# Will this change to a Trainium2 kernel pass its check?

The kernel runs 3 model parts in a row (glmedge, zamba, falcon3) on the 8 cores of one Trainium2 chip. It is written with Tile and Bass and kept as a source tree under src/, which a build step joins into one file. The check builds it, runs it in the instruction-level simulator with the race detector on, and compares the outputs with a reference. The source before the change passes.

## The change

~~~diff
--- a/src/common/kernel.py
+++ b/src/common/kernel.py
@@ -1,6 +1,7 @@
 from src.common.arena import Arena
 from src.common.consts import Consts
 from src.common.exchange import Exchange
+from src.common.pipeline import Pipeline
 from src.common.root import Root
 from src.common.stream import Stream
 from src.common.tables import Tables
@@ -16,6 +17,7 @@
         self.root = Root(self)
         self.tables = Tables(self.nc)
         self.stream = Stream(self)
+        self.pipe = Pipeline(self)
         self.loom.stream = Side(self.stream.flow(), 26000)
         self.vectors = Vectors(self)
         self.early_rank = self.nc.gpsimd.partition_id()
--- /dev/null
+++ b/src/common/pipeline.py
@@ -0,0 +1,27 @@
+class Pipeline:
+    def __init__(self, k):
+        self.k, self.nc, self.turn = k, k.nc, 0
+        self.filled, self.by_act, self.by_dve = (k.tc.alloc_semaphore(f"pipe_{name}") for name in ("filled", "by_act", "by_dve"))
+    def piece(self, products, used, evacuate=None):
+        self.turn += 1
+        done = {}
+        with self.k.tc.tile_critical(name=f"pipe_{self.turn}", done=done) as section:
+            for bank, stationary, moving, first, last in products:
+                matmul = self.nc.tensor.matmul(bank, stationary, moving, start=first, stop=last)
+            matmul.then_inc(self.filled, 1)
+            done[self.filled, 1] = used
+            if evacuate:
+                done |= evacuate()
+        self.k.stream.mark = section.name
+    def act(self, emit):
+        self.nc.scalar.wait_ge(self.filled, 1)
+        emit().then_inc(self.by_act, 1)
+    def dve(self, emit, after_act=0):
+        self.nc.vector.wait_ge(self.filled, 1)
+        if after_act:
+            self.nc.vector.wait_ge(self.by_act, after_act)
+        emit().then_inc(self.by_dve, 1)
+    def copy_out(self, on_dve, out, bank, finished):
+        (self.dve if on_dve else self.act)(lambda: (self.nc.vector.tensor_copy if on_dve else self.nc.scalar.copy)(out, bank))
+        return {(self.by_dve if on_dve else self.by_act, 1): finished}
+
--- a/src/common/stream.py
+++ b/src/common/stream.py
@@ -23,7 +23,7 @@
         _, tile, pieces, run = self.queue.popleft()
         section = self.load(tile, *pieces, run=run)
         if self.mark:
-            self.k.tc.add_manual_dep(section, self.mark.ins.name, BEHIND, reason="the stream follows PE")
+            self.k.tc.add_manual_dep(section, self.mark, BEHIND, reason="the stream follows PE")
         return sum(dst.nbytes() for dst, _ in pieces)
     def flow(self):
         while True:
@@ -51,6 +51,8 @@
     def __getitem__(self, at):
         n, columns = at if isinstance(at, tuple) else (at, slice(None))
         return self.tiles[n // self.each][:, n % self.each, columns]
+    def tiles_of(self, first, last):
+        return self.tiles[first // self.each : -(-last // self.each)]
 def in_turn(*each):
     for loads in zip(*each):
         yield from loads
--- a/src/common/tables.py
+++ b/src/common/tables.py
@@ -3,17 +3,17 @@
 class Tables:
     def __init__(self, nc):
         self.nc, self.loaded = nc, None
-    def _use(self, name):
+    def use(self, name):
         if self.loaded != name:
             self.nc.scalar.preload_act_table_set(name)
             self.loaded = name
     def exp(self, out, in_, **how):
-        self._use(LOG_EXP)
+        self.use(LOG_EXP)
         self.nc.scalar.activation(out, in_, ACT.Exp, **how)
     def log(self, out, in_, **how):
-        self._use(LOG_EXP)
+        self.use(LOG_EXP)
         self.nc.scalar.activation(out, in_, ACT.Ln, **how)
     def silu(self, out, in_, **how):
-        self._use(SILU)
+        self.use(SILU)
         self.nc.scalar.activation(out, in_, ACT.Silu, **how)
 
--- a/src/glmedge/mlp.py
+++ b/src/glmedge/mlp.py
@@ -1,30 +1,43 @@
 from src.common.exchange import sums
 from src.common.norms import rstd_of_parts
 from src.common.residual import PARTIAL
+from src.common.tables import SILU as SILU_SET
 from src.common.transposes import turn
-from src.common.types import ALU, BF16, CORES, KT, OWN, P, TILES, WIDTH
+from src.common.types import ACT, ALU, BF16, CORES, KT, OWN, P, TILES, WIDTH
 from src.glmedge.config import EPS, HIDDEN
 from src.glmedge.plan import FACTORS, HID, HID_T, SILU
 HALF, BLOCKS = HIDDEN // 2, HIDDEN // P
+EACH = 4
 def factor(k, g, i):
     yield k.exchange.left(("b", i))
     g.factor[i] = g.stat(i, place=FACTORS)
     rstd_of_parts(k, g.factor[i][:], sums(k.exchange.b[i][:]), WIDTH, EPS)
 def gate_up(k, g, i, halves):
-    nc = k.nc
-    banks = [[k.arena.main(2 * half + n, "gate_up") for n in range(2)] for half in halves]
-    for n in range(KT):
-        x = k.exchange.operand(i, n)
-        for half, bank in zip(halves, banks):
-            at = slice(half * HALF, half * HALF + HALF)
-            for to, w in zip(bank, (g.gate, g.up)):
-                k.stream.mark = nc.tensor.matmul(to[:, :HALF], x, w[n, at], start=n == 0, stop=n == KT - 1)
-        yield 2 * HALF * len(halves)
-    for half, (gate, up) in zip(halves, banks):
-        silu = k.arena.tile(SILU, [P, HALF], BF16, "silu", half)
-        k.tables.silu(silu[:], gate[:, :HALF], scale=g.factor[i][:])
-        hid = g.hid[i, half] = k.arena.tile(HID, [P, HALF], BF16, "hid", half)
-        nc.vector.scalar_tensor_tensor(hid[:], up[:, :HALF], g.factor[i][:], silu[:], ALU.mult, ALU.mult)
+    nc, pipe, factor = k.nc, k.pipe, g.factor[i]
+    banks = {half: [k.arena.main(2 * half + n, "gate_up") for n in range(2)] for half in halves}
+    silu = {half: k.arena.tile(SILU, [P, HALF], BF16, "silu", half) for half in halves}
+    for half in halves:
+        g.hid[i, half] = k.arena.tile(HID, [P, HALF], BF16, "hid", half)
+    def evacuate():
+        for count, half in enumerate(halves, 1):
+            gate, up = banks[half]
+            pipe.act(lambda: nc.scalar.activation(silu[half][:], gate[:, :HALF], ACT.Silu, scale=factor[:]))
+            out = g.hid[i, half][:]
+            pipe.dve(lambda: nc.vector.scalar_tensor_tensor(out, up[:, :HALF], factor[:], silu[half][:], ALU.mult, ALU.mult), after_act=count)
+        finished = [factor, *(t for half in halves for t in (*banks[half], silu[half], g.hid[i, half]))]
+        return {(pipe.by_act, len(halves)): [], (pipe.by_dve, len(halves)): finished}
+    for first in range(0, KT, EACH):
+        products = [
+            (bank[:, :HALF], k.exchange.operand(i, n), w[n, slice(half * HALF, half * HALF + HALF)], n == 0, n == KT - 1)
+            for n in range(first, first + EACH) for half in halves for bank, w in zip(banks[half], (g.gate, g.up))
+        ]
+        used = [k.exchange.b[i], *(t for w in (g.gate, g.up) for t in w.tiles_of(first, first + EACH))]
+        if first + EACH < KT:
+            pipe.piece(products, used + [bank for half in halves for bank in banks[half]])
+        else:
+            k.tables.use(SILU_SET)
+            pipe.piece(products, used, evacuate)
+        yield 2 * HALF * len(halves) * EACH
 def turn_hidden(k, g, i, half):
     if half == 0:
         g.hid_t[i] = k.arena.tile(HID_T, [P, BLOCKS, P], BF16, "hid_t", i)
@@ -34,15 +47,14 @@
     (k.nc.scalar.copy if half else k.nc.vector.tensor_copy)(to, bank[:, : BLOCKS // 2, :])
     yield HALF
 def down(k, g, i):
-    nc = k.nc
+    pipe, hid_t = k.pipe, g.hid_t[i]
     partial = k.arena.tile(PARTIAL, [P, CORES, OWN + 2], BF16, "partial", i)
     for c in range(4):
         bank = k.arena.main(2 + c % 2 if c < 2 or i == TILES - 1 else c % 2, "down")
-        for m in range(BLOCKS):
-            w = g.down[m, slice(512 * c, 512 * c + 512)]
-            k.stream.mark = nc.tensor.matmul(bank[:], g.hid_t[i][:, m, :], w, start=m == 0, stop=m == BLOCKS - 1)
-            yield 512
-        copy = nc.vector.tensor_copy if c % 2 else nc.scalar.copy
-        copy(partial[:, 2 * c : 2 * c + 2, :OWN], bank[:].rearrange("p (s c) -> p s c", s=2))
+        out = partial[:, 2 * c : 2 * c + 2, :OWN]
+        products = [(bank[:], hid_t[:, m, :], g.down[m, slice(512 * c, 512 * c + 512)], m == 0, m == BLOCKS - 1) for m in range(BLOCKS)]
+        evacuate = lambda: pipe.copy_out(c % 2, out, bank[:].rearrange("p (s c) -> p s c", s=2), [bank, partial])
+        pipe.piece(products, [hid_t, *g.down.tiles], evacuate)
+        yield 512 * BLOCKS
     k.exchange.scatter(("a", i), k.exchange.a[i][:, :, :OWN], partial[:, :, :OWN])
 
--- a/src/glmedge/qkv.py
+++ b/src/glmedge/qkv.py
@@ -7,7 +7,7 @@
         x = k.exchange.operand(i, n)
         for at, w in ((slice(0, 256), g.wq), (slice(256, 384), g.wk), (slice(384, 512), g.wv)):
             first, last = n == 0 and at.start == 0, n == KT - 1 and at.stop == 512
-            k.stream.mark = nc.tensor.matmul(bank[:, at], x, w[n], start=first, stop=last, skip_group_check=True)
+            k.stream.mark = nc.tensor.matmul(bank[:, at], x, w[n], start=first, stop=last, skip_group_check=True).ins.name
         yield 512
     g.qk[i] = k.arena.tile(QK, [P, 384], F32, "qk", i)
     nc.scalar.activation(g.qk[i][:], bank[:, :384], ACT.Copy, scale=g.factor[i][:])
--- a/src/glmedge/wo.py
+++ b/src/glmedge/wo.py
@@ -5,7 +5,7 @@
     bank = k.arena.wide("wo") if side else k.arena.pair("wo")[0]
     for n in range(KT):
         mixed = k.exchange.a[i][:, n // 2, n % 2 * P : n % 2 * P + P]
-        k.stream.mark = nc.tensor.matmul(bank[:, :OWN], mixed, g.wo[n], start=n == 0, stop=n == KT - 1)
+        k.stream.mark = nc.tensor.matmul(bank[:, :OWN], mixed, g.wo[n], start=n == 0, stop=n == KT - 1).ins.name
         if not side:
             yield OWN
     rounded = k.arena.tile(ROUNDED, [P, OWN], BF16, "x1_bf16", i)
--- a/src/zamba/inproj.py
+++ b/src/zamba/inproj.py
@@ -27,10 +27,10 @@
     bank = z.u_bank[i][1]
     z.steps[i] = bank[:, P : P + HEADS]
     for n in range(KT):
-        k.stream.mark = nc.tensor.matmul(z.steps[i], k.exchange.operand(i, n), z.wdt[:, n, :], start=n == 0, stop=n == KT - 1)
+        k.stream.mark = nc.tensor.matmul(z.steps[i], k.exchange.operand(i, n), z.wdt[:, n, :], start=n == 0, stop=n == KT - 1).ins.name
         yield 50
     for n in range(KT):
-        k.stream.mark = nc.tensor.matmul(bank[:, :P], z.wbc[:, n, :], k.exchange.operand(i, n), start=n == 0, stop=n == KT - 1)
+        k.stream.mark = nc.tensor.matmul(bank[:, :P], z.wbc[:, n, :], k.exchange.operand(i, n), start=n == 0, stop=n == KT - 1).ins.name
         yield P
     to_tokens(k, z, i, z.row[i], slice(TILES_U - 1, TILES_U))
 def project_values(k, z, i, tiles):
@@ -39,7 +39,7 @@
         for n in range(KT):
             w = z.wval[n, m * P : m * P + P]
             to = bank[:, m * P : m * P + P]
-            k.stream.mark = k.nc.tensor.matmul(to, w, k.exchange.operand(i, n), start=n == 0, stop=n == KT - 1)
+            k.stream.mark = k.nc.tensor.matmul(to, w, k.exchange.operand(i, n), start=n == 0, stop=n == KT - 1).ins.name
             yield P
     if m == TILES_U - 2:
         to_tokens(k, z, i, z.row[i], slice(0, TILES_U - 1))
@@ -47,7 +47,7 @@
     bank = k.arena.main(2, "z")
     for n in range(KT):
         to = bank[:, :CHANNELS]
-        k.stream.mark = k.nc.tensor.matmul(to, k.exchange.operand(i, n), z.wz[n], start=n == 0, stop=n == KT - 1)
+        k.stream.mark = k.nc.tensor.matmul(to, k.exchange.operand(i, n), z.wz[n], start=n == 0, stop=n == KT - 1).ins.name
         yield CHANNELS
     z.silu_z[i] = k.arena.tile(SILU_Z, [P, CHANNELS], BF16, "silu_z", i)
     k.tables.silu(z.silu_z[i][:], bank[:, :CHANNELS], scale=z.factor[i][:])
--- a/src/zamba/out.py
+++ b/src/zamba/out.py
@@ -20,7 +20,7 @@
         bank, copy = k.arena.main(2 + c % 2, "zout"), (nc.vector.tensor_copy if c % 2 else nc.scalar.copy)
         for m in range(4):
             w = z.wo[m, slice(512 * c, 512 * c + 512)]
-            k.stream.mark = nc.tensor.matmul(bank[:], mix_t[:, m, :], w, start=m == 0, stop=m == 3)
+            k.stream.mark = nc.tensor.matmul(bank[:], mix_t[:, m, :], w, start=m == 0, stop=m == 3).ins.name
             yield 512
         copy(partial[:, 2 * c : 2 * c + 2, :OWN], bank[:].rearrange("p (s c) -> p s c", s=2))
     k.exchange.scatter(("a", i), k.exchange.a[i][:], partial[:])
~~~

## Review

The diff moves gate_up and down in src/glmedge/mlp.py into tile_critical sections with manual semaphores and a done map. The first question, from the names in the diff: where are gate_up, down, turn_hidden, factor, SILU, HID, HID_T and FACTORS placed and called in src/, and with which halves?

~~~text
$ grep -rnE 'gate_up|mlp\.|down\(|turn_hidden|factor\(|\bSILU\b|\bHID\b|HID_T|FACTORS|tile_critical|stream\.mark|\.mark\b' src
src/schedule.py:41:        yield from mlp.factor(k, g, 2)
src/schedule.py:45:    first, second = Side(mlp.factor(k, g, 0)), Side(mlp.factor(k, g, 1))
src/schedule.py:48:    loom.weave(mlp.gate_up(k, g, 0, (0, 1)), second, last)
src/schedule.py:57:            loom.weave(mlp.gate_up(k, g, i + 1, (0,)), keys_0, *sides)
src/schedule.py:65:        loom.weave(mlp.turn_hidden(k, g, i, 0))
src/schedule.py:66:        loom.weave(mlp.turn_hidden(k, g, i, 1))
src/schedule.py:67:        loom.weave(mlp.down(k, g, i), *sides)
src/schedule.py:70:            loom.weave(mlp.gate_up(k, g, i + 1, (1,)), keys_0, *sides)
src/common/arena.py:5:    "gate_up": 49152,
src/common/stream.py:12:        self.mark = None
src/common/stream.py:16:        with self.k.tc.tile_critical(name=f"load_{self.turn}", done={(sem, 16 * len(pieces)): [tile]}) as section:
src/common/stream.py:25:        if self.mark:
src/common/stream.py:26:            self.k.tc.add_manual_dep(section, self.mark.ins.name, BEHIND, reason="the stream follows PE")
src/common/tables.py:2:LOG_EXP, SILU = "natural_log_exp_and_others", "silu_and_others"
src/common/tables.py:17:        self._use(SILU)
src/zamba/inproj.py:30:        k.stream.mark = nc.tensor.matmul(z.steps[i], k.exchange.operand(i, n), z.wdt[:, n, :], start=n == 0, stop=n == KT - 1)
src/zamba/inproj.py:33:        k.stream.mark = nc.tensor.matmul(bank[:, :P], z.wbc[:, n, :], k.exchange.operand(i, n), start=n == 0, stop=n == KT - 1)
src/zamba/inproj.py:42:            k.stream.mark = k.nc.tensor.matmul(to, w, k.exchange.operand(i, n), start=n == 0, stop=n == KT - 1)
src/zamba/inproj.py:50:        k.stream.mark = k.nc.tensor.matmul(to, k.exchange.operand(i, n), z.wz[n], start=n == 0, stop=n == KT - 1)
src/zamba/out.py:23:            k.stream.mark = nc.tensor.matmul(bank[:], mix_t[:, m, :], w, start=m == 0, stop=m == 3)
src/glmedge/prologue.py:8:        factor(k, g, i)
src/glmedge/prologue.py:24:        factor(k, g, i)
src/glmedge/prologue.py:25:def factor(k, g, i):
src/glmedge/mlp.py:7:from src.glmedge.plan import FACTORS, HID, HID_T, SILU
src/glmedge/mlp.py:9:def factor(k, g, i):
src/glmedge/mlp.py:11:    g.factor[i] = g.stat(i, place=FACTORS)
src/glmedge/mlp.py:13:def gate_up(k, g, i, halves):
src/glmedge/mlp.py:15:    banks = [[k.arena.main(2 * half + n, "gate_up") for n in range(2)] for half in halves]
src/glmedge/mlp.py:21:                k.stream.mark = nc.tensor.matmul(to[:, :HALF], x, w[n, at], start=n == 0, stop=n == KT - 1)
src/glmedge/mlp.py:24:        silu = k.arena.tile(SILU, [P, HALF], BF16, "silu", half)
src/glmedge/mlp.py:26:        hid = g.hid[i, half] = k.arena.tile(HID, [P, HALF], BF16, "hid", half)
src/glmedge/mlp.py:28:def turn_hidden(k, g, i, half):
src/glmedge/mlp.py:30:        g.hid_t[i] = k.arena.tile(HID_T, [P, BLOCKS, P], BF16, "hid_t", i)
src/glmedge/mlp.py:36:def down(k, g, i):
src/glmedge/mlp.py:43:            k.stream.mark = nc.tensor.matmul(bank[:], g.hid_t[i][:, m, :], w, start=m == 0, stop=m == BLOCKS - 1)
src/glmedge/plan.py:7:WO, GATE, UP, DOWN = Place("wo", 0), Place("gate_up", 0), Place("gate_up", 24576), Place("down", 0)
src/glmedge/plan.py:10:STATS, FACTORS = Place("temp_b", 14080, 32, 16), Place("const", 4064, 32, TILES)
src/glmedge/plan.py:14:SILU, HID, HID_T = Place("temp_a", 0, 768, 2), Place("temp_a", 1536, 768, 2), Place("temp_a", 3072, 1536, 2)
src/glmedge/wo.py:8:        k.stream.mark = nc.tensor.matmul(bank[:, :OWN], mixed, g.wo[n], start=n == 0, stop=n == KT - 1)
src/glmedge/qkv.py:10:            k.stream.mark = nc.tensor.matmul(bank[:, at], x, w[n], start=first, stop=last, skip_group_check=True)
(41 lines in all)
~~~

The grep gave the placements in src/glmedge/plan.py and the calls in src/schedule.py: gate_up with (0, 1), (0,) and (1,), down at line 67. Hazards to check: SILU and HID have two slots for two halves, banks are reused between down and gate_up, and the done map may cover too few tiles. What order does src/schedule.py give around lines 36 to 75, and which sides weave in?

~~~text
$ cat -n src/schedule.py | sed -n '1,80p'
1	from concourse import mybir
2	from src.common.weave import Side, drain
3	from src.falcon3 import chain as falcon3_chain, keys, rope as falcon3_rope
4	from src.falcon3.plan import Falcon3
5	from src.glmedge import attention, finish as glmedge_finish, mlp, prologue, qkv, wo
6	from src.glmedge.plan import Glmedge
7	from src.zamba import chain, finish as zamba_finish, inproj, out
8	from src.zamba.plan import Zamba
9	ENGINES = {getattr(mybir.EngineType, name) for name in ("PE", "Activation", "DVE", "Pool", "SP")}
10	def loads(k, g, z, f):
11	    g.load_first()
12	    g.load_rest()
13	    for layer in (g, z, f):
14	        layer.load_vectors()
15	def attention_part(k, g):
16	    loom, due = k.loom, k.exchange.due
17	    loom.weave(prologue.first_norm(k, g, 0))
18	    attend = []
19	    for i in range(3):
20	        norm = Side(prologue.first_norm(k, g, i + 1) if i < 2 else iter(()))
21	        loom.weave(qkv.project(k, g, i), norm, *attend)
22	        drain(norm)
23	        if i == 0:
24	            g.load_own()
25	            k.vectors.load()
26	        attend.append(Side(attention.attend(k, g, i)))
27	    loom.until(lambda: attend[1].done, *attend)
28	    loom.reach(due["a", 0], *attend)
29	    k.vectors.turn()
30	    loom.weave(wo.attention_out(k, g, 0), attend[2])
31	    norm = Side(wo.second_norm(k, g, 0))
32	    loom.until(lambda: norm.done, norm, attend[2])
33	    loom.reach(due["a", 1], attend[2])
34	    loom.weave(wo.attention_out(k, g, 1), attend[2])
35	    norm = Side(wo.second_norm(k, g, 1))
36	    loom.until(lambda: norm.done and attend[2].done, norm, attend[2])
37	    def last_tile():
38	        yield k.exchange.left(("a", 2))
39	        yield from wo.attention_out(k, g, 2, side=True)
40	        yield from wo.second_norm(k, g, 2)
41	        yield from mlp.factor(k, g, 2)
42	    return Side(last_tile())
43	def mlp_part(k, g, z, f, last):
44	    loom = k.loom
45	    first, second = Side(mlp.factor(k, g, 0)), Side(mlp.factor(k, g, 1))
46	    loom.until(lambda: first.done, first, last)
47	    k.stream.need("gate and up")
48	    loom.weave(mlp.gate_up(k, g, 0, (0, 1)), second, last)
49	    k.read_rank()
50	    z.load_weights()
51	    loom.until(lambda: last.done and second.done, second, last)
52	    z.make_constants()
53	    f.make_constants()
54	    sides, keys_0 = [], Side(keys.turn_keys(k, f, 0), 8000)
55	    for i in range(3):
56	        if i < 2:
57	            loom.weave(mlp.gate_up(k, g, i + 1, (0,)), keys_0, *sides)
58	        else:
59	            drain(keys_0)
60	            z.start()
61	            loom.until(lambda: 0 in z.row, *sides)
62	            k.stream.need("states")
63	            loom.weave(inproj.project_steps_and_states(k, z, 0), *sides)
64	        k.stream.need("down")
65	        loom.weave(mlp.turn_hidden(k, g, i, 0))
66	        loom.weave(mlp.turn_hidden(k, g, i, 1))
67	        loom.weave(mlp.down(k, g, i), *sides)
68	        sides.append(Side(finished(k, g, z, i), 3000 if i < 2 else 0))
69	        if i < 2:
70	            loom.weave(mlp.gate_up(k, g, i + 1, (1,)), keys_0, *sides)
71	    return sides
72	def finished(k, g, z, i):
73	    end = glmedge_finish.finish(k, g, i)
74	    while i not in g.x2:
75	        yield next(end)
76	    after = next(end, 0)
77	    yield k.exchange.left(("b", i)) + (8000, 9000, 5000)[i]
78	    yield from inproj.factors(k, z, i)
79	    if after:
80	        yield 1000
~~~

The grep shows the stream already using tile_critical with a done map at src/common/stream.py line 16, and the diff changes the manual dependency at line 26 to take self.mark, which the new pieces set to a section name. How does the stream take its semaphores, which engine issues its loads, and what are tiles and each in the weight class that tiles_of slices?

~~~text
$ cat -n src/common/stream.py | sed -n '1,60p'
1	from collections import deque
2	from concourse import mybir
3	from src.common.arena import Place
4	from src.common.types import BF16, P
5	DEPTH, RUN = 16, 512
6	RATE = 190.0
7	BEHIND = mybir.DependencyInfo(mybir.DependencyClass.Sync, mybir.DependencyReason.DATA)
8	class Stream:
9	    def __init__(self, k):
10	        self.k, self.turn, self.queue = k, 0, deque()
11	        self.ring = [k.tc.alloc_semaphore(f"stream_{n}") for n in range(DEPTH)]
12	        self.mark = None
13	    def load(self, tile, *pieces, run=RUN):
14	        sem = self.ring[self.turn % DEPTH]
15	        self.turn += 1
16	        with self.k.tc.tile_critical(name=f"load_{self.turn}", done={(sem, 16 * len(pieces)): [tile]}) as section:
17	            for dst, src in pieces:
18	                self.k.nc.sync.dma_start(dst, src, max_dma_last_dim=run).then_inc(sem, 16)
19	        return section
20	    def add(self, label, tile, *pieces, run=RUN):
21	        self.queue.append((label, tile, pieces, run))
22	    def _next(self):
23	        _, tile, pieces, run = self.queue.popleft()
24	        section = self.load(tile, *pieces, run=run)
25	        if self.mark:
26	            self.k.tc.add_manual_dep(section, self.mark.ins.name, BEHIND, reason="the stream follows PE")
27	        return sum(dst.nbytes() for dst, _ in pieces)
28	    def flow(self):
29	        while True:
30	            yield self._next() / RATE if self.queue else 500
31	    def need(self, label):
32	        while any(one[0] == label for one in self.queue):
33	            self._next()
34	class Weight:
35	    VIEWS = {"tile": "(n p) c -> p n c", "run": "(p n) c -> p n c", "pair": "(r p j) c -> p r j c"}
36	    def __init__(self, k, place, name, rows, columns, each, order="tile"):
37	        self.k, self.each, self.order, self.tiles = k, each, order, []
38	        for first in range(0, rows // P, each):
39	            at = Place(place.region, place.offset + first * columns * 2)
40	            self.tiles.append(k.arena.tile(at, [P, each, columns], BF16, f"{name}_{first}"))
41	    def loads(self, source):
42	        pairs = self.order == "pair"
43	        view = source.rearrange(self.VIEWS[self.order], p=P, **({"j": 2} if pairs else {}))
44	        step = self.each // 2 if pairs else self.each
45	        for i, tile in enumerate(self.tiles):
46	            to = tile[:].rearrange("p (r j) c -> p r j c", j=2) if pairs else tile[:]
47	            yield tile, (to, view[:, i * step : i * step + step])
48	    def add(self, label, source):
49	        for tile, piece in self.loads(source):
50	            self.k.stream.add(label, tile, piece)
51	    def __getitem__(self, at):
52	        n, columns = at if isinstance(at, tuple) else (at, slice(None))
53	        return self.tiles[n // self.each][:, n % self.each, columns]
54	def in_turn(*each):
55	    for loads in zip(*each):
56	        yield from loads
~~~

The grep and the diff show that gate_up and down take banks from arena.main and tiles from arena.tile; the region sizes begin at src/common/arena.py line 5. How does the arena place a tile, and map main(n), pair and wide onto banks?

~~~text
$ cat -n src/common/arena.py | sed -n '1,80p'
1	from typing import NamedTuple
2	from concourse.bass import MemoryType
3	from src.common.types import BF16, F32, P
4	REGIONS = {
5	    "gate_up": 49152,
6	    "down": 24576,
7	    "qkv": 16384,
8	    "wo": 8192,
9	    "zin": 37120,
10	    "ring_a": 3 * 4128,
11	    "ring_b": 3 * 4128,
12	    "small_x": 1024,
13	    "const": 4288,
14	    "resid": 6784,
15	    "partial": 2 * 4128,
16	    "temp_a": 9216,
17	    "temp_b": 23072,
18	}
19	BANK = 2048
20	class Place(NamedTuple):
21	    region: str
22	    offset: int
23	    size: int = 0
24	    copies: int = 1
25	    def at(self, i):
26	        return START[self.region] + self.offset + (i % self.copies) * self.size
27	def starts():
28	    at, out = 0, {}
29	    for name, size in REGIONS.items():
30	        assert size % 32 == 0, name
31	        out[name] = at
32	        at += size
33	    return out
34	START = starts()
35	class Arena:
36	    MAIN, SIDE, SINGLE = (0, 2), (4,), (6, 7)
37	    def __init__(self, tc, stack):
38	        self.sbuf = stack.enter_context(tc.sbuf_pool(name="arena", bufs=1))
39	        self.psum = stack.enter_context(tc.psum_pool(name="banks", bufs=1))
40	        self.turn = {self.MAIN: 0, self.SIDE: 0, self.SINGLE: 0}
41	    def tile(self, place, shape, dtype, name, i=0):
42	        width = 4 if dtype == F32 else 2
43	        for n in shape[1:]:
44	            width *= n
45	        end = place.offset + (place.size * place.copies if place.size else width)
46	        assert end <= REGIONS[place.region] and (not place.size or width <= place.size), (name, end, width)
47	        return self.sbuf.tile(list(shape), dtype, name=f"{name}_{i}", offset=place.at(i))
48	    def _banks(self, name, slots, size, dtype):
49	        self.turn[slots] += 1
50	        at = slots[(self.turn[slots] - 1) % len(slots)] * BANK
51	        return self.psum.tile([P, size // (4 if dtype == F32 else 2)], dtype, name=name, offset=at)
52	    def pair(self, name):
53	        self.turn[self.MAIN] += 1
54	        at = self.MAIN[(self.turn[self.MAIN] - 1) % len(self.MAIN)]
55	        return [self.psum.tile([P, 512], F32, name=f"{name}_{n}", offset=(at + n) * BANK) for n in range(2)]
56	    def main(self, n, name):
57	        return self.psum.tile([P, 512], F32, name=name, offset=n * BANK)
58	    def wide(self, name):
59	        return self._banks(name, self.SIDE, 2 * BANK, F32)
60	    def single(self, name, dtype=F32):
61	        return self._banks(name, self.SINGLE, BANK, dtype)
~~~

Before the change, src/common/stream.py line 26 took a matmul name. Open: hid slot reuse, since schedule.py line 57 runs gate_up for i+1 before turn_hidden at lines 65 and 66, while plan.py line 14 gives two HID slots. What does turn_hidden read in mlp.py, and where does the old tail of gate_up allocate?

~~~text
$ cat -n src/glmedge/mlp.py | sed -n '1,50p'
1	from src.common.exchange import sums
2	from src.common.norms import rstd_of_parts
3	from src.common.residual import PARTIAL
4	from src.common.transposes import turn
5	from src.common.types import ALU, BF16, CORES, KT, OWN, P, TILES, WIDTH
6	from src.glmedge.config import EPS, HIDDEN
7	from src.glmedge.plan import FACTORS, HID, HID_T, SILU
8	HALF, BLOCKS = HIDDEN // 2, HIDDEN // P
9	def factor(k, g, i):
10	    yield k.exchange.left(("b", i))
11	    g.factor[i] = g.stat(i, place=FACTORS)
12	    rstd_of_parts(k, g.factor[i][:], sums(k.exchange.b[i][:]), WIDTH, EPS)
13	def gate_up(k, g, i, halves):
14	    nc = k.nc
15	    banks = [[k.arena.main(2 * half + n, "gate_up") for n in range(2)] for half in halves]
16	    for n in range(KT):
17	        x = k.exchange.operand(i, n)
18	        for half, bank in zip(halves, banks):
19	            at = slice(half * HALF, half * HALF + HALF)
20	            for to, w in zip(bank, (g.gate, g.up)):
21	                k.stream.mark = nc.tensor.matmul(to[:, :HALF], x, w[n, at], start=n == 0, stop=n == KT - 1)
22	        yield 2 * HALF * len(halves)
23	    for half, (gate, up) in zip(halves, banks):
24	        silu = k.arena.tile(SILU, [P, HALF], BF16, "silu", half)
25	        k.tables.silu(silu[:], gate[:, :HALF], scale=g.factor[i][:])
26	        hid = g.hid[i, half] = k.arena.tile(HID, [P, HALF], BF16, "hid", half)
27	        nc.vector.scalar_tensor_tensor(hid[:], up[:, :HALF], g.factor[i][:], silu[:], ALU.mult, ALU.mult)
28	def turn_hidden(k, g, i, half):
29	    if half == 0:
30	        g.hid_t[i] = k.arena.tile(HID_T, [P, BLOCKS, P], BF16, "hid_t", i)
31	    bank = k.arena.single("hid_t", BF16)[:].rearrange("p (n f) -> p n f", n=8)
32	    turn(k.nc, k.consts, bank, [g.hid[i, half][:, m * P : m * P + P] for m in range(BLOCKS // 2)])
33	    to = g.hid_t[i][:, half * BLOCKS // 2 : (half + 1) * BLOCKS // 2, :]
34	    (k.nc.scalar.copy if half else k.nc.vector.tensor_copy)(to, bank[:, : BLOCKS // 2, :])
35	    yield HALF
36	def down(k, g, i):
37	    nc = k.nc
38	    partial = k.arena.tile(PARTIAL, [P, CORES, OWN + 2], BF16, "partial", i)
39	    for c in range(4):
40	        bank = k.arena.main(2 + c % 2 if c < 2 or i == TILES - 1 else c % 2, "down")
41	        for m in range(BLOCKS):
42	            w = g.down[m, slice(512 * c, 512 * c + 512)]
43	            k.stream.mark = nc.tensor.matmul(bank[:], g.hid_t[i][:, m, :], w, start=m == 0, stop=m == BLOCKS - 1)
44	            yield 512
45	        copy = nc.vector.tensor_copy if c % 2 else nc.scalar.copy
46	        copy(partial[:, 2 * c : 2 * c + 2, :OWN], bank[:].rearrange("p (s c) -> p s c", s=2))
47	    k.exchange.scatter(("a", i), k.exchange.a[i][:, :, :OWN], partial[:, :, :OWN])
~~~

The tail of gate_up allocates silu and hid after its last yield, and turn_hidden reads g.hid[i, half] later; the change moves the allocations before the first matmul. Since src/schedule.py line 57 runs that gate_up ahead of lines 65 and 66, the decider is loom.weave: when does it run what stands after the last yield?

~~~text
$ grep -rnE '.*' src/common/weave.py
1:COLUMNS_PER_NS = 1.5
2:class Side:
3:    def __init__(self, steps, wait=0):
4:        self.steps, self.wait, self.done = steps, wait, False
5:    def pass_time(self, ns):
6:        self.wait -= ns
7:        while not self.done and self.wait <= 0:
8:            wait = next(self.steps, None)
9:            self.done, self.wait = wait is None, wait or 0
10:    def drain(self):
11:        for _ in self.steps:
12:            pass
13:        self.done = True
14:def drain(*sides):
15:    for side in sides:
16:        side.drain()
17:class Loom:
18:    def __init__(self):
19:        self.clock, self.stream = 0, None
20:    def _pass_time(self, ns, sides):
21:        self.clock += ns
22:        for side in sides:
23:            side.pass_time(ns)
24:    def weave(self, main, *sides):
25:        for columns in main:
26:            ns = columns / COLUMNS_PER_NS
27:            self._pass_time(ns, sides)
28:            self.stream.pass_time(ns)
29:    def until(self, ready, *sides):
30:        while not ready():
31:            self._pass_time(250, sides)
32:    def reach(self, time, *sides):
33:        self.until(lambda: self.clock >= time, *sides)
~~~

src/common/weave.py lines 24 to 28 exhaust the generator, so gate_up(1, (0,)) emits its hid write before turn_hidden(0, 0) reads hid[0, 0] in the same slot of plan.py line 14. The decider is whether a whole section waits for that slot and whether the scheduler may move turn_hidden ahead: what do the docs say on tile_critical and priority?

~~~text
$ grep -rnE 'tile_critical|[Pp]rogram order|deadlock|in.order|out.of.order|priority' docs
(library or docs, not printed)
~~~

The grep pointed to docs/trainium-docs/programming-models/02-tile.md, which describes instruction order, critical sections and the done map. Does a section wait as a whole, on which engines, and how do tiles missing from done or the section's semaphores get treated?

~~~text
$ cat -n docs/trainium-docs/programming-models/02-tile.md | sed -n '78,157p'
(library or docs, not printed)
~~~

Lines 110 to 157 say that Tile preserves dependencies and not traced order, that with done= it orders a body instruction behind earlier work on its tensors, with special cases listed there, and that listed values count from section entry. Still open is a slot whose old reader, turn_hidden, is traced later. What do the numbered items after line 157 demand of pool tiles and order?

~~~text
$ cat -n docs/trainium-docs/programming-models/02-tile.md | sed -n '158,216p'
(library or docs, not printed)
~~~

The numbered items at lines 168 to 180 list what the kernel itself has to take care of. Lines 184 and 206 say that inside a manual_schedule region a listed engine keeps written order, and that the build ends in a deadlock when the slot one instruction waits for is freed by nothing but another instruction written further down for its own engine. schedule.py line 9 lists five engines in ENGINES. Does src/ wrap the traced kernel in manual_schedule with that list?

~~~text
$ grep -rnE 'manual_schedule|ENGINES|issue_after|no_sync_barrier|reuse_waits|TileContext|def turn\b|matmul\(.*transpose|tensor\.transpose' src
src/schedule.py:9:ENGINES = {getattr(mybir.EngineType, name) for name in ("PE", "Activation", "DVE", "Pool", "SP")}
src/schedule.py:119:    with k.tc.manual_schedule(engines=ENGINES):
src/common/transposes.py:1:def turn(nc, consts, bank, blocks):
src/common/transposes.py:4:        nc.tensor.transpose(bank[:columns, n, :rows], block, consts.ident[:rows, :rows])
src/common/vectors.py:34:    def turn(self):
~~~

The grep shows manual_schedule(engines=ENGINES) at src/schedule.py line 119 and the PE transpose of turn at src/common/transposes.py line 4. If the region holds mlp_part, PE keeps the written order, in which gate_up(1, (0,)) stands before turn_hidden(0, 0). What does the block after line 119 of src/schedule.py contain?

~~~text
$ cat -n src/schedule.py | sed -n '81,140p'
81	        yield from end
82	def zamba_part(k, g, z, f, sides):
83	    loom = k.loom
84	    turned = Side(keys.turn_keys(k, f, 1))
85	    ends, before = [turned], None
86	    def first_output():
87	        yield from zamba_finish.finish(k, z, 0, g.x2[0])
88	        yield 3000
89	        while not turned.done:
90	            yield 500
91	        falcon3_rope.spread_zero(k, f)
92	        yield from falcon3_chain.decode(k, f, z.x3[0])
93	    for i in range(3):
94	        rest = sides + ends
95	        if i:
96	            loom.until(lambda: i in z.row, *rest)
97	            loom.weave(inproj.project_steps_and_states(k, z, i), *filter(None, [before]), *rest)
98	        first = Side(chain.decays_and_links(k, z, i))
99	        k.stream.need("values")
100	        loom.weave(inproj.project_values(k, z, i, (0, 1)), *filter(None, [before]), first, *rest)
101	        if before:
102	            loom.until(lambda: before.done, before, first, *rest)
103	            k.stream.need("out")
104	            loom.weave(out.project_out(k, z, i - 1), first, *rest)
105	            ends.append(Side(first_output() if i == 1 else zamba_finish.finish(k, z, i - 1, g.x2[i - 1])))
106	            rest = sides + ends
107	        loom.weave(inproj.project_values(k, z, i, (2, 3)), first, *rest)
108	        before = Side(chain.values_and_mix(k, z, i))
109	        k.stream.need("gate")
110	        loom.weave(inproj.project_gate(k, z, i), first, before, *rest)
111	        loom.until(lambda: first.done, first, before, *rest)
112	    loom.until(lambda: before.done, before, *ends)
113	    loom.weave(out.project_out(k, z, 2), *ends)
114	    k.root.store()
115	    ends.append(Side(zamba_finish.finish(k, z, 2, g.x2[2])))
116	    loom.until(lambda: all(side.done for side in sides + ends), *sides, *ends)
117	def run(k):
118	    g, z, f = Glmedge(k), Zamba(k), Falcon3(k)
119	    with k.tc.manual_schedule(engines=ENGINES):
120	        loads(k, g, z, f)
121	        sides = mlp_part(k, g, z, f, attention_part(k, g))
122	        f.load_weights()
123	        zamba_part(k, g, z, f, sides)
~~~

src/schedule.py lines 119 to 123 put mlp_part inside the region, so PE keeps gate_up(1, (0,)) ahead of turn_hidden(0, 0). Still open is whether the scheduler holds a whole section, PE matmuls included, until each pool slot of its tiles is free. What do the library lines on critical sections, slots and the deadlock message show?

~~~text
$ grep -rnE 'Deadlock detected|critical.*(slot|alloc|unit|whole|schedul)|(slot|unit|whole|schedul).*critical|manual_schedule.*(section|critical)|as (one|a) (unit|instruction)' lib/concourse
(library or docs, not printed)
~~~

The last grep did not show whether a section is held whole until its pool slots are free; it showed a slot report built into the deadlock message in lib/concourse/tile_scheduler.py near line 145, and that point stays open. Does the check refuse the order in which gate_up(1, (0,)) needs the hid slot that a later PE transpose frees?

## Verdict

1. The change puts gate_up's last four n values, the ACT silu and the DVE hid write in one tile_critical section.
2. plan.py line 14 gives HID two slots, chosen by half (arena.py lines 25 and 47). So hid[1, 0] takes the bytes of hid[0, 0].
3. schedule.py lines 57 and 65 write gate_up(1, (0,)) before turn_hidden(0, 0), whose PE transposes read hid[0, 0] (mlp.py line 32, transposes.py line 4).
4. Before, the DVE write at mlp.py line 27 alone needed that slot. PE could finish its matmuls, go on to the transposes and free it.
5. Lines 119 to 121 of schedule.py keep PE in written order. Now PE's matmuls belong to the section that writes hid[1, 0]. If the scheduler holds the section until its slots are free, the section waits for transposes that stand behind it on PE: a cycle. That holding is likely but was not read; waits per instruction alone would let it pass.
6. Counts: filled rises by 1 per section, by_act and by_dve by the listed values; the documentation counts from section entry. In gate_up's last section ACT waits for filled, and DVE for filled and by_act; in down's sections the one copying engine waits for filled. This closes the semaphore hazard.
7. Banks 0 to 3, weights, silu, factor, hid_t and partial stand in done at the value after their last use in the body. This closes early release.
8. Point 5 weighs most and likely ends in a refused build.

Forecast: deadlock.

## The check

~~~text
tile_stack_glmedge_zamba_falcon3.py: 48 modules, 1550 lines
E   concourse.bass_interp.DeadlockException: Deadlock detected!
E   Tile hid_0_985 (needed by I-3957, InstRemoteWaitInc from src/common/pipeline.py:8) is waiting for a slot of tag 'offset=182080 bytes=768 bufs=1 align_bytes=32' of pool 'arena' (bufs=1); all of that tag's slots are held by hid_0_804.
E   If the tiles on a line above must be live at the same time, raise bufs= for their tag or give some of them another tag.
E   If tiles on the same bytes must be live at the same time, give one of them other bytes, for example with offset= or a larger ring window.
Core 0 deadlocked waiting for tile slot hid_0_985 (space=SB, bytes=98304, tag=Some("offset=182080 bytes=768 bufs=1 align_bytes=32_arena_95")) in I-3957
(cores stuck: [0]; every core's waits and its program are in check.log)
1 failed
~~~

## Finding the cause

The message bears on the open point: an instruction from src/common/pipeline.py line 8, where the section is opened, needs hid_0_985, whose 768 bytes at offset 182080 are held by hid_0_804. A cure could give half 0 of the next tile other bytes, or write turn_hidden earlier. Which places lie in region temp_a, at which offsets, and who else may use bytes from 6144 up to its 9216?

~~~text
$ grep -rnE 'Place\(|temp_a' src
src/common/arena.py:16:    "temp_a": 9216,
src/common/arena.py:20:class Place(NamedTuple):
src/common/stream.py:39:            at = Place(place.region, place.offset + first * columns * 2)
src/common/consts.py:4:AT = {name: Place("const", 256 * i) for i, name in enumerate(("ident", "upto", "after", "ones", "hide"))}
src/common/consts.py:5:EPSILONS = Place("const", 256 * len(AT))
src/common/vectors.py:4:RAW, TURNED, ROW, SPREAD = Place("const", 1344), Place("const", 1600), Place("const", 1728), Place("const", 2304)
src/common/vectors.py:5:PAIRS_RAW, PAIRS = Place("const", 4160), Place("const", 4192)
src/common/exchange.py:4:RING_A, RING_B = Place("ring_a", 0, 4128, 3), Place("ring_b", 0, 4128, 3)
src/common/exchange.py:5:SMALL = Place("small_x", 0)
src/common/residual.py:6:X1, ROUNDED, X2, X3 = Place("resid", 0, 1024, TILES), Place("resid", 3072, 512, TILES), Place("resid", 3072), Place("resid", 0)
src/common/residual.py:7:SENT, JUNK = Place("resid", 4608, 544, TILES), Place("resid", 6240)
src/common/residual.py:8:PARTIAL, TOTAL = Place("partial", 0, 4128, 2), Place("temp_a", 8192)
src/zamba/plan.py:6:WZ, WVAL, WBC, WDT, WO = Place("zin", 0), Place("zin", 16384), Place("zin", 32768), Place("zin", 36864), Place("qkv", 0)
src/zamba/plan.py:7:SKIP = Place("const", 3936)
src/zamba/plan.py:8:U, INTER, TAPS_D, SKIP_D = (Place("temp_b", at) for at in (0, 3872, 14592, 19712))
src/zamba/plan.py:9:VAL_T, GATED = Place("temp_b", 4896), Place("temp_b", 4896)
src/zamba/plan.py:10:PUT, GET = Place("temp_b", 5920, 256, TILES), Place("temp_b", 6688)
src/zamba/plan.py:11:VAL_DT, MIX_T, DECAYED = Place("temp_b", 6944), Place("temp_b", 6944), Place("temp_b", 7968, 1024, 2)
src/zamba/plan.py:12:STEPS, FADE, CROSS = Place("temp_b", 10016), Place("temp_b", 10016), Place("temp_b", 12064)
src/zamba/plan.py:13:FACTOR_ROW, DIAGONAL, DECAYS = Place("temp_b", 12832, 512, 2), Place("temp_b", 13856), Place("temp_b", 14368)
src/zamba/plan.py:14:SILU_Z, SMALL, STATS = Place("temp_b", 20736, 1024, 2), Place("temp_b", 22784, 32, 5), Place("temp_b", 14464, 32, 4)
src/glmedge/plan.py:6:WQ, WK, WV = Place("qkv", 0), Place("qkv", 8192), Place("qkv", 12288)
src/glmedge/plan.py:7:WO, GATE, UP, DOWN = Place("wo", 0), Place("gate_up", 0), Place("gate_up", 24576), Place("down", 0)
src/glmedge/plan.py:8:X, X_OWN = Place("down", 0, 4096, TILES), Place("zin", 32768)
src/glmedge/plan.py:9:COS, SIN, GAIN, GAIN_RAW = (Place("const", at) for at in (3456, 3648, 3840, 3904))
src/glmedge/plan.py:10:STATS, FACTORS = Place("temp_b", 14080, 32, 16), Place("const", 4064, 32, TILES)
src/glmedge/plan.py:11:QK, TURNED_QK, BY_COS, BY_SIN = (Place("temp_b", at) for at in (0, 1536, 2304, 3072))
src/glmedge/plan.py:12:V, K_T, Q_T = Place("temp_b", 3840, 256, TILES), Place("temp_b", 4608), Place("temp_b", 5376, 512, 2)
src/glmedge/plan.py:13:PROBS, PROBS_T, MIXED = Place("temp_b", 6400, 1536, 2), Place("temp_b", 9472, 1536, 2), Place("temp_b", 12544, 512, TILES)
src/glmedge/plan.py:14:SILU, HID, HID_T = Place("temp_a", 0, 768, 2), Place("temp_a", 1536, 768, 2), Place("temp_a", 3072, 1536, 2)
src/falcon3/plan.py:5:WQ, WK, WV, WO = Place("gate_up", 0), Place("gate_up", 16384), Place("gate_up", 24576), Place("gate_up", 32768)
src/falcon3/plan.py:6:VALUES, KEYS_T = Place("down", 0), (Place("wo", 0), Place("down", 16384))
src/falcon3/plan.py:7:SEL, SEL_X, BY_ROW = Place("const", 3968), Place("const", 4000), Place("const", 4224)
src/falcon3/plan.py:8:KEYS = Place("temp_b", 0, 2048, 4), Place("temp_a", 0, 2048, 4)
src/falcon3/plan.py:9:BY_COS, BY_SIN, TURNED, V_NEW, PART = (Place("temp_a", at) for at in (0, 1024, 2048, 2560, 0))
src/falcon3/plan.py:10:Q_SPREAD, SCORES, PROBS = Place("temp_a", 4096), Place("temp_a", 4096), Place("temp_a", 5152)
src/falcon3/plan.py:11:X_T, OUT = Place("temp_a", 6144), Place("temp_a", 6144)
src/falcon3/plan.py:13:    Place("temp_a", at) for at in (7168, 7296, 7360, 7424, 7488, 7616, 7680, 7712, 5696)
src/falcon3/plan.py:15:ROWS_T, SENT = Place("temp_a", 7840), Place("temp_a", 3072)
src/falcon3/plan.py:52:            tile = self.tile(Place(VALUES.region, VALUES.offset + first * 1024), [P, 4, 2 * HEAD], BF16, f"values{first}")
~~~

The grep showed that bytes 6144 to 8192 of temp_a belong to the later falcon3 places, among them the last of four KEYS copies, and that TOTAL starts at 8192. Three HID slots with HID_T moved up to 3840 would end at 6912. Where does falcon3 allocate KEYS, and where is turn_keys made?

~~~text
$ grep -rnE 'KEYS\b|turn_keys|X_T\b|OUT\b|TOTAL\b|STATS\b|load_weights|load_keys|\.hid\b|hid_t' src
src/schedule.py:50:    z.load_weights()
src/schedule.py:54:    sides, keys_0 = [], Side(keys.turn_keys(k, f, 0), 8000)
src/schedule.py:84:    turned = Side(keys.turn_keys(k, f, 1))
src/schedule.py:122:        f.load_weights()
src/common/residual.py:8:PARTIAL, TOTAL = Place("partial", 0, 4128, 2), Place("temp_a", 8192)
src/common/residual.py:15:    total = k.arena.tile(TOTAL, [P, OWN], F32, "total")
src/zamba/plan.py:11:VAL_DT, MIX_T, DECAYED = Place("temp_b", 6944), Place("temp_b", 6944), Place("temp_b", 7968, 1024, 2)
src/zamba/plan.py:14:SILU_Z, SMALL, STATS = Place("temp_b", 20736, 1024, 2), Place("temp_b", 22784, 32, 5), Place("temp_b", 14464, 32, 4)
src/zamba/plan.py:25:        return self.k.arena.tile(STATS, [P, 1], F32, "zstat", n)
src/zamba/plan.py:63:    def load_weights(self):
src/zamba/out.py:6:from src.zamba.plan import MIX_T
src/zamba/out.py:12:    mix_t = z.mix_t[i] = k.arena.tile(MIX_T, [P, 4, P], BF16, "mix_t", i)
src/glmedge/mlp.py:20:        g.hid[i, half] = k.arena.tile(HID, [P, HALF], BF16, "hid", half)
src/glmedge/mlp.py:25:            out = g.hid[i, half][:]
src/glmedge/mlp.py:27:        finished = [factor, *(t for half in halves for t in (*banks[half], silu[half], g.hid[i, half]))]
src/glmedge/mlp.py:43:        g.hid_t[i] = k.arena.tile(HID_T, [P, BLOCKS, P], BF16, "hid_t", i)
src/glmedge/mlp.py:44:    bank = k.arena.single("hid_t", BF16)[:].rearrange("p (n f) -> p n f", n=8)
src/glmedge/mlp.py:45:    turn(k.nc, k.consts, bank, [g.hid[i, half][:, m * P : m * P + P] for m in range(BLOCKS // 2)])
src/glmedge/mlp.py:46:    to = g.hid_t[i][:, half * BLOCKS // 2 : (half + 1) * BLOCKS // 2, :]
src/glmedge/mlp.py:50:    pipe, hid_t = k.pipe, g.hid_t[i]
src/glmedge/mlp.py:55:        products = [(bank[:], hid_t[:, m, :], g.down[m, slice(512 * c, 512 * c + 512)], m == 0, m == BLOCKS - 1) for m in range(BLOCKS)]
src/glmedge/mlp.py:57:        pipe.piece(products, [hid_t, *g.down.tiles], evacuate)
src/glmedge/plan.py:10:STATS, FACTORS = Place("temp_b", 14080, 32, 16), Place("const", 4064, 32, TILES)
src/glmedge/plan.py:28:        self.v, self.x1, self.factor, self.qk, self.hid, self.hid_t = {}, {}, {}, {}, {}, {}
src/glmedge/plan.py:30:    def stat(self, n, width=1, place=STATS):
src/falcon3/mix.py:4:from src.falcon3.plan import DIAGONAL, MIX_T, P_NEW, PROBS_T, STATS
src/falcon3/mix.py:12:    column = f.tile(STATS, [P, 1], F32, "p_new_column")
src/falcon3/mix.py:36:    mix_t = f.tile(MIX_T, [P, 2, ROWS], BF16, "fmix_t")
src/falcon3/plan.py:8:KEYS = Place("temp_b", 0, 2048, 4), Place("temp_a", 0, 2048, 4)
src/falcon3/plan.py:11:X_T, OUT = Place("temp_a", 6144), Place("temp_a", 6144)
src/falcon3/plan.py:12:Q_T, K_NEW, DIAGONAL, P_NEW, MIX_T, FACTOR, STATS, SQUARES, PROBS_T = (
src/falcon3/plan.py:43:    def load_weights(self):
src/falcon3/finish.py:3:from src.falcon3.plan import OUT
src/falcon3/finish.py:12:    y = f.tile(OUT, [BATCH, 2 * OWN], BF16, "fout")
src/falcon3/scores.py:4:from src.falcon3.plan import PROBS, SCORES, STATS
src/falcon3/scores.py:24:    stats, own = f.tile(STATS, [P, 4], F32, "fstats"), f.tile(PROBS, [P, BATCH], F32, "own_new")
src/falcon3/qkv.py:4:from src.falcon3.plan import FACTOR, X_T
src/falcon3/qkv.py:12:    x_t = f.x_t = f.tile(X_T, [P, KT, GROUP], BF16, "fx_t")
src/falcon3/keys.py:4:from src.falcon3.plan import KEYS, KEYS_T
src/falcon3/keys.py:7:    raw = k.arena.tile(KEYS[half], [P, 2, 2 * HEAD], BF16, f"keys{half}", n)
(41 lines in all)
~~~

The grep showed KEYS[half] allocated at src/falcon3/keys.py line 7, with half 0 in temp_b and half 1 in temp_a by src/falcon3/plan.py line 8, and turn_keys for half 1 made at schedule.py line 84, after mlp_part. Could any piece of half 1 be started before the last turn_hidden and down?

~~~text
$ cat -n src/falcon3/keys.py | sed -n '1,40p'
1	from src.common.transposes import turn
2	from src.common.types import BF16, P
3	from src.falcon3.config import BATCH, CACHE, HEAD
4	from src.falcon3.plan import KEYS, KEYS_T
5	PAIRS = BATCH // 4
6	def load_pair(k, f, half, n):
7	    raw = k.arena.tile(KEYS[half], [P, 2, 2 * HEAD], BF16, f"keys{half}", n)
8	    first = 2 * (PAIRS * half + n)
9	    source = f.cached("k_past", slice(first, first + 2))
10	    k.stream.load(raw, *((raw[:, b, :], source[:, b, :]) for b in range(2)))
11	    return raw
12	def turn_keys(k, f, half):
13	    f.keys[half] = k.arena.tile(KEYS_T[half], [P, BATCH // 2, 2, CACHE], BF16, f"keys_t{half}")
14	    raw = [load_pair(k, f, half, n) for n in range(PAIRS)]
15	    yield 15000
16	    for n in range(PAIRS):
17	        yield 3000
18	        bank = k.arena.single("keys_bank", BF16)[:].rearrange("p (n f) -> p n f", n=8)
19	        turn(k.nc, k.consts, bank, [raw[n][:, b, (2 * s + e) * P : (2 * s + e + 1) * P] for b in range(2) for e in range(2) for s in range(2)])
20	        copy = k.nc.vector.tensor_copy if n % 2 else k.nc.scalar.copy
21	        copy(f.keys[half][:, 2 * n : 2 * n + 2], bank.rearrange("p (b e s) f -> p b e (s f)", b=2, e=2))
~~~

src/falcon3/keys.py lines 12 to 14 allocate half 1 when turn_keys runs, and schedule.py builds that side at line 84, after mlp_part at line 121 has been traced. So bytes up to 6912 of temp_a are free for the MLP until then. Does a third HID slot, with HID_T moved up by 768 bytes, let the scheduler place the section?

The message names hid_0_985, needed in a section opened at src/common/pipeline.py line 8, and hid_0_804, which holds its 768 bytes. src/glmedge/plan.py line 14 gives HID one slot per half, so hid[1, 0] takes the bytes of hid[0, 0]. src/schedule.py line 57 writes gate_up(1, (0,)) before turn_hidden(0, 0) at line 65, whose PE transposes are the last readers of hid[0, 0]. Line 119 keeps PE in written order. Before the change the DVE write alone waited for the slot, and PE went on to the transposes. Now evacuate, inside the piece on the last n values, puts that write in one section with PE matmuls. The section waits for the slot, and the transposes stand behind the section on PE.

~~~diff
--- a/src/glmedge/mlp.py
+++ b/src/glmedge/mlp.py
@@ -17,7 +17,7 @@
     banks = {half: [k.arena.main(2 * half + n, "gate_up") for n in range(2)] for half in halves}
     silu = {half: k.arena.tile(SILU, [P, HALF], BF16, "silu", half) for half in halves}
     for half in halves:
-        g.hid[i, half] = k.arena.tile(HID, [P, HALF], BF16, "hid", half)
+        g.hid[i, half] = k.arena.tile(HID, [P, HALF], BF16, "hid", 2 * i + half)
     def evacuate():
         for count, half in enumerate(halves, 1):
             gate, up = banks[half]
--- a/src/glmedge/plan.py
+++ b/src/glmedge/plan.py
@@ -11,7 +11,7 @@
 QK, TURNED_QK, BY_COS, BY_SIN = (Place("temp_b", at) for at in (0, 1536, 2304, 3072))
 V, K_T, Q_T = Place("temp_b", 3840, 256, TILES), Place("temp_b", 4608), Place("temp_b", 5376, 512, 2)
 PROBS, PROBS_T, MIXED = Place("temp_b", 6400, 1536, 2), Place("temp_b", 9472, 1536, 2), Place("temp_b", 12544, 512, TILES)
-SILU, HID, HID_T = Place("temp_a", 0, 768, 2), Place("temp_a", 1536, 768, 2), Place("temp_a", 3072, 1536, 2)
+SILU, HID, HID_T = Place("temp_a", 0, 768, 2), Place("temp_a", 1536, 768, 3), Place("temp_a", 3840, 1536, 2)
 AT_ONCE = 16
 class Glmedge:
     def __init__(self, k):
~~~

The check likely passes: with slots taken as (2 * i + half) modulo 3, each hid tile finds a slot whose former transposes are written before it, and HID_T ends at 6912, below TOTAL at 8192. What could still fail is another tile that a section holds against written order.

~~~text
tile_stack_glmedge_zamba_falcon3.py: 48 modules, 1550 lines
Relative error of output 0 in the simulator: 4.297e-03
Relative error of output 1 in the simulator: 6.472e-03
Relative error of output 2 in the simulator: 7.220e-03
1 passed
~~~

The fix was run again with one part left out at a time (lines of the changed kernel):
- src/glmedge/mlp.py:20: needed; without it: E   concourse.bass_interp.DeadlockException: Deadlock detected!
- src/glmedge/plan.py:14: needed; without it: E   concourse.bass_interp.DeadlockException: Deadlock detected!

## Why

In the changed src/glmedge/mlp.py, the last piece of gate_up(1, (0,)) puts PE matmuls and the DVE write of hid[1, 0] into one section. HID in src/glmedge/plan.py had one slot per half, so that tile needed the bytes of hid[0, 0]. Their last readers, the PE transposes of turn_hidden(0, 0), are written later, and src/schedule.py line 119 keeps PE in written order. The build stopped with hid_0_985, needed from the line that opens the section, waiting for the slot held by hid_0_804. With three slots the check passed; without either edited line it deadlocked again. The runs varied the slots, not the section or the order.

Here, needing a slot that later-written PE transposes free passed for a lone DVE write and failed for a section with PE matmuls, which passed once a third slot removed that need.

Read before the verdict: src/schedule.py:1-80, src/common/stream.py:1-60, src/common/arena.py:1-80, src/glmedge/mlp.py:1-50, docs/trainium-docs/programming-models/02-tile.md:78-157, docs/trainium-docs/programming-models/02-tile.md:158-216, src/schedule.py:81-140.
